# Will this change to a Trainium2 kernel pass its check?

The kernel runs 3 model parts in a row (siglip, confl, internlm) on the 8 cores of one Trainium2 chip. It is written with Tile and Bass and kept as a source tree under src/, which a build step joins into one file. The check builds it, runs it in the instruction-level simulator with the race detector on, and compares the outputs with a reference. The source before the change passes.

## The change

~~~diff
--- a/src/internlm/keys.py
+++ b/src/internlm/keys.py
@@ -1,15 +1,19 @@
 from src.internlm import plan
 GROUP = 8
 def chunk(nc, a, s, stream, c, banks):
-    t = nc.tensor
+    t, out = nc.tensor, a["kTc"][:, plan.KB * c : plan.KB * c + plan.KB, :]
+    raw, turned = out.rearrange("p b e -> p (b e)"), out.rearrange("p b (q r) -> p b q r", q=plan.KQ)
     t.wait_ge(*stream.at(plan.KEY[c]))
     for i in range(2):
         ps, n = a.b16(banks[i]), 2 * c + i
         if n > 1:
             t.wait_ge(s.kt_act, n - 1)
-        for b in range(GROUP):
-            x = t.transpose(ps[:, b * 128 : b * 128 + 128], a["kTc"][:, GROUP * n + b, :], a["ident"][:, :])
+        for r in range(GROUP):
+            lo = (GROUP * i + r) * 128
+            x = t.transpose(ps[:, r * 128 : r * 128 + 128], raw[:, lo : lo + 128], a["ident"][:, :])
         x.then_inc(s.kt_pe, 1)
-        nc.scalar.wait_ge(s.kt_pe, n + 1)
-        nc.scalar.copy(a["kTc"][:, GROUP * n : GROUP * n + GROUP, :].rearrange("p b s -> p (b s)"), ps).then_inc(s.kt_act, 1)
+    nc.scalar.wait_ge(s.kt_pe, 2 * c + 2)
+    for i in range(2):
+        src = a.b16(banks[i]).rearrange("p (r b q) -> p b q r", r=GROUP, b=plan.KB)
+        nc.scalar.copy(turned[:, :, :, GROUP * i : GROUP * i + GROUP], src).then_inc(s.kt_act, 1)
 
--- a/src/internlm/plan.py
+++ b/src/internlm/plan.py
@@ -1,18 +1,18 @@
 FIRST = 42
-KEY = (*range(FIRST, FIRST + 5), FIRST + 14, FIRST + 15, FIRST + 16)
-W = FIRST + 8
-VALS = (FIRST + 5, FIRST + 6, FIRST + 7, FIRST + 17)
+KEY = (*range(FIRST, FIRST + 6), FIRST + 7, FIRST + 15)
+VALS = (FIRST + 6, FIRST + 8, FIRST + 16, FIRST + 17)
+W = FIRST + 9
 WO = FIRST + 18
-KB, VB = 16, 32
+KB, KQ, VB = 16, 8, 32
 def vectors(vec, row, ins):
     for t in range(2):
         vec.add(f"ilm_g{t}", ins["internlm_g_a"][1024 * t : 1024 * t + 1024], 8)
     for n in ("cos", "sin"):
         row.add(n, ins[f"internlm_{n}"][0, :], starts=(0, 64))
 def keys(nc, a, stream, ins, chunks):
-    src = ins["internlm_k_past"].rearrange("b k s e -> s (b k) e")
+    src = ins["internlm_k_past"].rearrange("(c b) k (q r) e -> c (b k q) (r e)", b=KB, q=KQ)
     for c in chunks:
-        stream.load(nc.sync, KEY[c], a["kTc"][:, KB * c : KB * c + KB, :], src[:, KB * c : KB * c + KB, :])
+        stream.load(nc.sync, KEY[c], a["kTc"][:, KB * c : KB * c + KB, :].rearrange("p b e -> p (b e)"), src[c, :, :])
 def values(nc, a, stream, ins, c):
     src = ins["internlm_v_past"].rearrange("b k s e -> s (b k) e")
     stream.load(nc.sync, VALS[c], a[f"v{c}"][:, :, :], src[:, VB * c : VB * c + VB, :])
--- a/src/prologue.py
+++ b/src/prologue.py
@@ -30,24 +30,23 @@
 def later(nc, a, s, stream, ins):
     wait = lambda sem, n: nc.sync.wait_ge(sem, ARRIVE * n)
     wait(s.gat[0], 1)
-    iplan.keys(nc, a, stream, ins, range(2))
+    iplan.keys(nc, a, stream, ins, range(3))
     wait(s.sct[0][1], 2)
     nc.sync.wait_ge(s.vec_pe, 3)
-    iplan.keys(nc, a, stream, ins, range(2, 5))
+    iplan.keys(nc, a, stream, ins, range(3, 6))
     wait(s.sct[1][1], 2)
     iplan.values(nc, a, stream, ins, 0)
     wait(s.sct[0][1], 3)
+    iplan.keys(nc, a, stream, ins, range(6, 7))
+    wait(s.sct[1][1], 3)
     iplan.values(nc, a, stream, ins, 1)
-    wait(s.sct[1][1], 3)
-    iplan.values(nc, a, stream, ins, 2)
     wait(s.gat[1], 3)
     iplan.weights(nc, a, stream, ins)
-    iplan.keys(nc, a, stream, ins, range(5, 7))
-    wait(s.sct[1][1], 4)
     iplan.keys(nc, a, stream, ins, range(7, 8))
     wait(s.gat[1], 4)
+    iplan.values(nc, a, stream, ins, 2)
+    wait(s.sct[1][1], 6)
     iplan.values(nc, a, stream, ins, 3)
-    wait(s.gat[1], 6)
     iplan.last(nc, a, stream, ins)
 def columns(nc, a, s, vt, vc):
     vectors.columns(nc, a, vt, a["rowT"], a.f32(4, vt.w), (s.vec_in3, 16 * len(vt.loads)), s.vec_pe)
~~~

## Review

The diff renumbers and reshapes the key loads in src/internlm/plan.py, reorders them in src/prologue.py and changes the copy layout of kTc in src/internlm/keys.py. Where in src/ are kTc, kt_pe, kt_act, the value tiles and the keys functions defined, called and waited for?

~~~text
$ grep -rnE 'kTc|kt_pe|kt_act|keys\.|iplan\.|KEY\b|VALS|plan\.KB|plan\.VB|f?"v\{|"v[0-3]"' src
src/prologue.py:17:    iplan.vectors(vc, vt, ins)
src/prologue.py:33:    iplan.keys(nc, a, stream, ins, range(2))
src/prologue.py:36:    iplan.keys(nc, a, stream, ins, range(2, 5))
src/prologue.py:38:    iplan.values(nc, a, stream, ins, 0)
src/prologue.py:40:    iplan.values(nc, a, stream, ins, 1)
src/prologue.py:42:    iplan.values(nc, a, stream, ins, 2)
src/prologue.py:44:    iplan.weights(nc, a, stream, ins)
src/prologue.py:45:    iplan.keys(nc, a, stream, ins, range(5, 7))
src/prologue.py:47:    iplan.keys(nc, a, stream, ins, range(7, 8))
src/prologue.py:49:    iplan.values(nc, a, stream, ins, 3)
src/prologue.py:51:    iplan.last(nc, a, stream, ins)
src/schedule.py:22:    key = lambda c: keys.chunk(nc, a, s, stream, c, (4, 7))
src/schedule.py:81:    nc.tensor.wait_ge(s.kt_act, 6)
src/schedule.py:85:        keys.chunk(nc, a, s, stream, c, (2, 3))
src/schedule.py:87:    nc.tensor.wait_ge(s.kt_act, 10)
src/internlm/mix.py:12:        part, c = divmod(b, plan.VB)
src/internlm/mix.py:14:            t.wait_ge(*stream.at(plan.VALS[part]))
src/internlm/mix.py:15:        x = t.matmul(out[:, b, :], a[f"v{part}"][:, c, :], a["iPT"][:, b, :], start=False, stop=b == B - 1, skip_group_check=True)
src/internlm/plan.py:2:KEY = (*range(FIRST, FIRST + 5), FIRST + 14, FIRST + 15, FIRST + 16)
src/internlm/plan.py:4:VALS = (FIRST + 5, FIRST + 6, FIRST + 7, FIRST + 17)
src/internlm/plan.py:15:        stream.load(nc.sync, KEY[c], a["kTc"][:, KB * c : KB * c + KB, :], src[:, KB * c : KB * c + KB, :])
src/internlm/plan.py:18:    stream.load(nc.sync, VALS[c], a[f"v{c}"][:, :, :], src[:, VB * c : VB * c + VB, :])
src/internlm/scores.py:17:        x = t.matmul(out[:, b, :], a["kTc"][:, b, :], a["qI"][:, b, :], start=b == 0, stop=b == B - 1, skip_group_check=True)
src/internlm/qkv.py:24:    t.wait_ge(s.kt_act, 16)
src/internlm/keys.py:5:    t.wait_ge(*stream.at(plan.KEY[c]))
src/internlm/keys.py:9:            t.wait_ge(s.kt_act, n - 1)
src/internlm/keys.py:11:            x = t.transpose(ps[:, b * 128 : b * 128 + 128], a["kTc"][:, GROUP * n + b, :], a["ident"][:, :])
src/internlm/keys.py:12:        x.then_inc(s.kt_pe, 1)
src/internlm/keys.py:13:        nc.scalar.wait_ge(s.kt_pe, n + 1)
src/internlm/keys.py:14:        nc.scalar.copy(a["kTc"][:, GROUP * n : GROUP * n + GROUP, :].rearrange("p b s -> p (b s)"), ps).then_inc(s.kt_act, 1)
src/common/plan.py:46:    yield chain(94464, 102656, ("v0", BF, 128, 32, 128))
src/common/plan.py:47:    yield chain(102656, 110848, ("v1", BF, 128, 32, 128))
src/common/plan.py:48:    yield chain(112096, 128480, ("v2", BF, 128, 32, 128), ("v3", BF, 128, 32, 128))
src/common/plan.py:53:    yield chain(175584, SLAB, ("kTc", BF, 128, 128, 128))
src/common/sems.py:6:cv_act sent kt_pe kt_act il_pe il_dve il_act il_sq fold_dve il_fold
~~~

The grep answered where kTc, kt_pe, kt_act and the value tiles occur: src/common/plan.py lines 46-53 place v0 to v3 and kTc, and src/schedule.py lines 81 and 87 and src/internlm/qkv.py line 24 wait on kt_act. Which other tiles share the bytes of v0, v1, v2, v3 and kTc, and which comments or rules fix their lifetimes?

~~~text
$ cat -n src/common/plan.py | sed -n '1,80p'
1	from concourse import mybir
2	BF, F = mybir.dt.bfloat16, mybir.dt.float32
3	SLAB = 208896
4	def chain(o, end, *items):
5	    out = {}
6	    for name, dtype, *shape in items:
7	        n = 4 if dtype == F else 2
8	        for s in shape[1:]:
9	            n *= s
10	        out[name] = (o, shape, dtype)
11	        o += -(-n // 32) * 32
12	    assert o <= end, (items[0][0], o, end)
13	    return out
14	def constants():
15	    yield chain(0, 2176, ("ident", BF, 128, 128), ("sel", BF, 128, 2, 32), ("gsum", F, 128, 128), ("selg", BF, 4, 128),
16	                ("perm", BF, 128, 128), ("fold", F, 128, 32), ("ident32", F, 128, 128), ("junk", F, 128, 8), ("ones", F, 128, 1))
17	    yield chain(2176, 11072, ("biasA", BF, 128, 9), ("gainA", F, 128, 9), ("colC", BF, 128, 96), ("vecS", F, 128, 64),
18	                ("vecC", F, 128, 96), ("taps", F, 128, 17), ("brow", BF, 4, 8, 288), ("qkvb", F, 128, 6), ("biasL", BF, 128, 4, 256))
19	def owner():
20	    both = lambda name, dtype, n: ((name + "0", dtype, 128, n), (name + "1", dtype, 128, n))
21	    yield chain(11072, 22528, ("xown", F, 128, 2, 288), *both("xn", BF, 288), *both("tmp", F, 288), ("normO", BF, 128, 2, 256),
22	                *both("hsend", BF, 288), ("st", F, 128, 2, 6), ("mv", F, 128, 2, 2), ("tot", F, 128, 2, 4), ("nw", F, 128, 2, 2, 4),
23	                *both("y0_", BF, 288), *both("y1_", BF, 256), ("y2", BF, 128, 256))
24	def exchange():
25	    both = lambda name, *shape: ((name + "0", BF, *shape), (name + "1", BF, *shape))
26	    yield chain(22528, 55296, *both("hall", 128, 8, 288), *both("part", 128, 2, 1152), *both("recv", 128, 2, 1152), *both("hid", 128, 5, 256))
27	    yield chain(22528, 50176, ("h1", BF, 128, 9, 512), ("xnat", BF, 128, 4, 1152), ("xn1_0", BF, 128, 1152), ("xn1_1", BF, 128, 1152),
28	                ("st1", F, 128, 4, 3, 6), ("mv1", F, 128, 4, 2), ("nx1", F, 128, 2, 2), ("nw1", F, 128, 2, 2, 2), ("x64", BF, 64, 1152))
29	    yield chain(50176, 55296, ("y2all", BF, 128, 8, 256))
30	def scratch():
31	    yield chain(55296, 67776, ("qT", BF, 128, 2, 512), ("kT", BF, 128, 2, 512), ("V", BF, 128, 4, 144), ("P", BF, 128, 3, 512),
32	                ("PT", BF, 128, 2, 512), ("mixT", BF, 128, 2, 512), ("sm", F, 128, 4, 4))
33	    yield chain(55296, 67776, ("rowS", BF, 1, 5632))
34	    yield chain(67776, 86272, ("cs", BF, 128, 2, 4, 32), ("cexp", BF, 128, 8, 128), ("cosT", BF, 128, 512), ("sinT", BF, 128, 512),
35	                ("swap", BF, 128, 128), ("diag", BF, 128, 15, 128), ("uT", BF, 128, 526), ("qraw", BF, 128, 512), ("kraw", BF, 128, 512),
36	                ("vraw", BF, 128, 2, 256), ("rt", F, 128, 2, 256), ("sig", F, 128, 2, 256), ("cst", F, 128, 4, 6), ("cmv", F, 128, 4, 2),
37	                ("csq", F, 128, 2, 4), ("ctot", F, 128, 2, 4), ("cstall", F, 128, 8, 8), ("cn", BF, 128, 4, 128))
38	    yield chain(68288, 70336, ("inverse", BF, 128, 3, 128))
39	    yield chain(77536, 86272, ("rowL", BF, 4, 10, 256))
40	    yield chain(67776, 86272, ("it1", F, 128, 256), ("it2", F, 128, 128), ("rot", F, 128, 128), ("prod", F, 128, 256), ("vT", BF, 128, 128),
41	                ("vN", BF, 128, 128), ("qI", BF, 128, 128, 2), ("sT", F, 128, 256), ("im", F, 128, 4), ("isum", F, 128, 8),
42	                ("iP", F, 128, 2, 128), ("iPb", BF, 128, 2, 128), ("idiag", BF, 128, 2, 128), ("iPT", BF, 128, 128, 2), ("mixI", BF, 128, 256))
43	def weights():
44	    yield chain(86272, 94464, ("normS", BF, 128, 4, 288), ("normL", BF, 128, 8, 256))
45	    yield chain(94880, 128480, ("sw_qkv", BF, 128, 3, 9, 144), ("sw_o", BF, 128, 2, 1152), ("sw_up", BF, 128, 9, 538), ("sw_down", BF, 128, 5, 1152))
46	    yield chain(94464, 102656, ("v0", BF, 128, 32, 128))
47	    yield chain(102656, 110848, ("v1", BF, 128, 32, 128))
48	    yield chain(112096, 128480, ("v2", BF, 128, 32, 128), ("v3", BF, 128, 32, 128))
49	    yield chain(128480, 175584, ("cw_f1up", BF, 128, 8, 512), ("cw_f1down", BF, 128, 4, 1024), ("cw_qkv", BF, 128, 3, 8, 128), ("cw_o", BF, 128, 1, 1024),
50	                ("cw_pw1", BF, 128, 2, 8, 128), ("cw_pw2", BF, 128, 1, 1024), ("cw_f2up", BF, 128, 8, 512), ("cw_f2down", BF, 128, 4, 1024))
51	    yield chain(128480, 144864, ("iw_qkv", BF, 128, 16, 512))
52	    yield chain(144864, 153056, ("iw_o", BF, 128, 2, 2048))
53	    yield chain(175584, SLAB, ("kTc", BF, 128, 128, 128))
54	    yield chain(191968, 208352, ("rowT", BF, 1, 2048), ("sg_qkv", BF, 128, 3, 9, 144))
55	def tables():
56	    for part in (constants, owner, exchange, scratch, weights):
57	        yield from part()
~~~

The grep showed src/schedule.py lines 22, 81, 85 and 87 calling keys.chunk with banks (4, 7) and (2, 3) and waiting for kt_act 6 and 10. In which order do the engines run the chunks, and which instructions read or write PSUM banks 2, 3, 4 and 7 around them?

~~~text
$ cat -n src/schedule.py | sed -n '1,80p'
1	from concourse import mybir
2	from src import prologue
3	from src.common import outputs, own, plan, vectors
4	from src.common.arena import Arena
5	from src.common.sems import Sems
6	from src.common.stream import Stream
7	from src.common.warm import table, warm
8	from src.confl import attn, chain, conv, ff, tables
9	from src.confl import plan as cplan
10	from src.confl import qkv as cqkv
11	from src.internlm import keys, mix, scores, spread
12	from src.internlm import qkv as iqkv
13	from src.siglip import attn as sattn
14	from src.siglip import chain as schain
15	from src.siglip import ff as sff
16	from src.siglip import start
17	ACT = mybir.ActivationFunctionType
18	BF = mybir.dt.bfloat16
19	def blocks(nc, a, s, stream, vs, vc, vt, full):
20	    S, C = (lambda n: a["vecS"][:, vs.col[n] :]), (lambda n: a["vecC"][:, vc.col[n] :])
21	    C1 = lambda n: C(n)[:, 0:1]
22	    key = lambda c: keys.chunk(nc, a, s, stream, c, (4, 7))
23	    got = lambda h, k, factor: chain.collect(nc, a, s, h, k, factor)
24	    take = lambda h: chain.handover(nc, a, s, h, 1, 288)
25	    go = lambda h, k, n: chain.settle(nc, a, s, h, k, n)
26	    out = lambda h, k: own.launch(nc, a, s, h, k, 256)
27	    def finish():
28	        vectors.keep(nc, a.f32(7, vs.w), a["vecS"][:, 0 : vs.w], (s.vec_pe, 2), s.vec_dve)
29	        for eng in (nc.scalar, nc.vector, nc.tensor):
30	            eng.wait_ge(s.vec_dve, 1)
31	    start.run(nc, a, s, stream, S("b_q"), finish)
32	    sattn.run(nc, a, s, stream)
33	    table(nc, a, ACT.Gelu_apprx_tanh, 0)
34	    schain.collect(nc, a, s, 0)
35	    schain.settle(nc, a, s, 0)
36	    own.launch(nc, a, s, 0, 0, 288)
37	    nc.tensor.wait_ge(s.at_x, 4)
38	    tables.norms(nc, a, s, stream)
39	    nc.vector.wait_ge(s.tab_act, 11)
40	    nc.tensor.wait_ge(s.tab_act, 11)
41	    prologue.columns(nc, a, s, vt, vc)
42	    schain.collect(nc, a, s, 1)
43	    up_bias = a["vecS"][:, vs.col["b_up"] : vs.col["b_up"] + 4], S("b_up_t")
44	    sff.up(nc, a, s, stream, 0, up_bias, {0: lambda: schain.settle(nc, a, s, 1), 1: lambda: own.launch(nc, a, s, 1, 0, 288)})
45	    tables.expand(nc, a, s, stream, a["taps"])
46	    cqkv.clear(nc, a, s)
47	    sff.down(nc, a, s, stream, 0, {})
48	    sff.up(nc, a, s, stream, 1, up_bias, {3: lambda: take(0), 4: lambda: go(0, 1, 0)})
49	    sff.down(nc, a, s, stream, 1, {1: lambda: out(0, 1)})
50	    table(nc, a, ACT.Silu, 1)
51	    tables.turn(nc, a, s)
52	    up1 = lambda h, hooks: ff.up(nc, a, s, stream, h, "f1", 10 + 4 * h, 2, C("b_f1up"), cplan.F1UP, hooks)
53	    down1 = lambda h, hooks: ff.down(nc, a, s, stream, h, "f1", 10 + 4 * h, (24 + 4 * h, 18 + 4 * h, 6), cplan.F1DOWN, hooks)
54	    up1(0, {2: lambda: take(1), 3: lambda: go(1, 1, 0)})
55	    down1(0, {0: lambda: out(1, 1)})
56	    nc.tensor.wait_ge(s.tab_dve, 3)
57	    key(0)
58	    up1(1, {1: lambda: got(0, 2, 0.5), 2: lambda: go(0, 2, 1), 3: lambda: own.launch(nc, a, s, 0, 2, 256, False)})
59	    down1(1, {})
60	    cqkv.project(nc, a, s, stream, 0, 3, (26, 6), C1, {1: lambda: got(1, 2, 0.5), 2: lambda: go(1, 2, 1)})
61	    out(1, 2)
62	    cqkv.rotate(nc, a, s, 0)
63	    cqkv.project(nc, a, s, stream, 1, 3, (26, 6), C1)
64	    table(nc, a, ACT.Exp, 2)
65	    cqkv.rotate(nc, a, s, 1)
66	    for h in range(2):
67	        outputs.send(nc, s, full[0], a[f"y0_{h}"][:, :], h, s.yout0)
68	    attn.run(nc, a, s, stream, 8, 4, (32, 26, 6))
69	    table(nc, a, ACT.Sigmoid, 3)
70	    for h in range(2):
71	        got(h, 3, 1.0)
72	        go(h, 3, 2)
73	        out(h, 3)
74	    key(1)
75	    nc.tensor.wait_ge(s.dn_act, 30)
76	    nc.tensor.wait_ge(s.dn_dve, 10)
77	    conv.glu(nc, a, s, stream, 0, 4, C1)
78	    key(2)
79	    conv.glu(nc, a, s, stream, 1, 4, C1)
80	    table(nc, a, ACT.Silu, 4)
~~~

The grep showed src/prologue.py lines 33-51 issuing the key and value loads in a fixed order, with stream.load indexed by KEY and VALS. What are the definitions of load and at in the stream, and what order or count do they need?

~~~text
$ cat -n src/common/stream.py | sed -n '1,60p'
1	RING = 16
2	class Stream:
3	    def __init__(self, tc):
4	        self.ring = [tc.alloc_semaphore(f"load{i}") for i in range(RING)]
5	    def at(self, i):
6	        return self.ring[i % RING], 16 * (i // RING + 1)
7	    def load(self, eng, i, out, in_):
8	        if i >= RING:
9	            eng.wait_ge(self.ring[i % RING], 16 * (i // RING))
10	        eng.dma_start(out=out, in_=in_).then_inc(self.ring[i % RING], 16)
~~~

src/common/stream.py lines 1-10 show a ring of 16 semaphores where each load from 16 up waits for its predecessor in the slot. src/common/plan.py lines 53-54 place rowT and sg_qkv on kTc from byte 191968, so chunks 4 to 6 share bytes with them, and the new order loads chunks 5 and 6 earlier. What do the waits in src/prologue.py order, and which loads precede later()?

~~~text
$ cat -n src/prologue.py | sed -n '1,70p'
1	from src.common import consts, vectors
2	from src.common.exchange import ARRIVE
3	from src.confl import plan as cplan
4	from src.internlm import plan as iplan
5	from src.siglip import entry, qkv
6	from src.siglip import plan as splan
7	def first(nc, a, s, stream, ins, vs, vc, vt):
8	    splan.vectors(vs, ins)
9	    vectors.load(nc.scalar, vs, a["rowS"], s.vec_in)
10	    splan.load(nc, a, stream, ins)
11	    consts.make(nc, a, s)
12	    nc.sync.wait_ge(*stream.at(splan.WV))
13	    splan.load_rest(nc, a, s, stream, ins)
14	    pid = nc.sync.partition_id()
15	    cplan.load(nc, a, stream, ins, pid)
16	    cplan.vectors(vc, vt, ins, pid)
17	    iplan.vectors(vc, vt, ins)
18	    vectors.load(nc.sync, vt, a["rowT"], s.vec_in3)
19	    vectors.load_columns(nc.sync, vc, a["colC"], s.vec_in2)
20	    nc.tensor.wait_ge(s.con_dve, 1)
21	    ps, loaded = a.f32(7, vs.w), (s.vec_in, 16 * len(vs.loads))
22	    vectors.columns(nc, a, vs, a["rowS"], ps, loaded, s.vec_pe, slice(0, 18))
23	    nc.scalar.wait_ge(s.vec_pe, 1)
24	    nc.scalar.copy(a["biasA"][:, :], ps[:, 0:9])
25	    nc.scalar.copy(a["gainA"][:, :], ps[:, 9:18]).then_inc(s.col_act, 1)
26	    qkv.clear(nc, a, s)
27	    entry.residual_load(nc, a, s, ins, nc.gpsimd.partition_id())
28	    nc.tensor.wait_ge(s.col_act, 1)
29	    vectors.columns(nc, a, vs, a["rowS"], ps, loaded, s.vec_pe, slice(18, None))
30	def later(nc, a, s, stream, ins):
31	    wait = lambda sem, n: nc.sync.wait_ge(sem, ARRIVE * n)
32	    wait(s.gat[0], 1)
33	    iplan.keys(nc, a, stream, ins, range(2))
34	    wait(s.sct[0][1], 2)
35	    nc.sync.wait_ge(s.vec_pe, 3)
36	    iplan.keys(nc, a, stream, ins, range(2, 5))
37	    wait(s.sct[1][1], 2)
38	    iplan.values(nc, a, stream, ins, 0)
39	    wait(s.sct[0][1], 3)
40	    iplan.values(nc, a, stream, ins, 1)
41	    wait(s.sct[1][1], 3)
42	    iplan.values(nc, a, stream, ins, 2)
43	    wait(s.gat[1], 3)
44	    iplan.weights(nc, a, stream, ins)
45	    iplan.keys(nc, a, stream, ins, range(5, 7))
46	    wait(s.sct[1][1], 4)
47	    iplan.keys(nc, a, stream, ins, range(7, 8))
48	    wait(s.gat[1], 4)
49	    iplan.values(nc, a, stream, ins, 3)
50	    wait(s.gat[1], 6)
51	    iplan.last(nc, a, stream, ins)
52	def columns(nc, a, s, vt, vc):
53	    vectors.columns(nc, a, vt, a["rowT"], a.f32(4, vt.w), (s.vec_in3, 16 * len(vt.loads)), s.vec_pe)
54	    vectors.keep(nc, a.f32(4, vt.w), a["taps"][:, :], (s.vec_pe, 3), s.vec_dve)
55	    vectors.keep(nc, a["colC"][:, 0 : vc.w], a["vecC"][:, 0 : vc.w], (s.vec_in2, 16 * len(vc.loads)), s.vec_dve)
56	    for eng in (nc.scalar, nc.vector):
57	        eng.wait_ge(s.vec_dve, 3)
~~~

src/prologue.py lines 30-51 do not show who posts sct and gat, only that the counts are multiples of ARRIVE; rowT is loaded at line 18 and read at lines 52-53. src/schedule.py stopped at line 80, with key(1) and key(2) still waiting behind the exchange rounds. Where do the later key chunks, the rounds and the waits on kt_act 6 and 10 stand after that line?

~~~text
$ cat -n src/schedule.py | sed -n '80,140p'
80	    table(nc, a, ACT.Silu, 4)
81	    nc.tensor.wait_ge(s.kt_act, 6)
82	    conv.taps(nc, a, s)
83	    iqkv.angles(nc, a)
84	    for c in (3, 4):
85	        keys.chunk(nc, a, s, stream, c, (2, 3))
86	    conv.norm(nc, a, s, C1)
87	    nc.tensor.wait_ge(s.kt_act, 10)
88	    for j, h in enumerate((1, 0)):
89	        conv.project(nc, a, s, stream, h, (40 + 4 * j, 30 + 2 * j, 10 + 2 * j), {})
90	    nc.tensor.wait_ge(s.cv_dve, 4)
91	    for h in (1, 0):
92	        got(h, 4, 1.0)
93	        go(h, 4, 3)
94	        out(h, 4)
95	        key(6 - h)
96	    up2 = lambda j, h, hooks: ff.up(nc, a, s, stream, h, "f2", 18 + 4 * j, 5, C("b_f2up"), cplan.F2UP, hooks)
97	    down2 = lambda j, h, hooks, later=None: ff.down(nc, a, s, stream, h, "f2", 18 + 4 * j, (48 + 4 * j, 34 + 4 * j, 14), cplan.F2DOWN, hooks, later)
98	    for t in range(2):
99	        iqkv.fold(nc, a, s, stream, C(f"ilm_g{t}"), t)
100	    up2(0, 1, {})
101	    down2(0, 1, {})
102	    up2(1, 0, {3: lambda: got(1, 5, 0.5)})
103	    def last_norm():
104	        own.average(nc, a, s, 1, 5)
105	        chain.final(nc, a, s, 1, 5)
106	        spread.square(nc, a, s)
107	    def last_spread():
108	        spread.average(nc, a, s, 11)
109	        spread.normalize(nc, a, s)
110	    rest = []
111	    down2(1, 0, {0: last_norm, 2: last_spread}, rest)
112	    spread.launch(nc, a, s)
113	    nc.gpsimd.wait_ge(s.gat[1], 96)
114	    for send in rest:
115	        send()
116	    key(7)
117	    warm(nc, a, 16, 0)
118	def tail(nc, a, s, full):
119	    outputs.send(nc, s, full[2], a["y1_1"][:, :], 0, s.yout1)
120	    table(nc, a, ACT.Exp, 5)
121	    iqkv.project(nc, a, s, 6)
122	    iqkv.rotate(nc, a, s)
123	    scores.cached(nc, a, s, lambda: own.total(nc, a, s, 0, 5, 256))
124	    scores.softmax(nc, a, s, lambda: own.update(nc, a, s, 0, 5, 256, 0.5))
125	    nc.sync.wait_ge(s.yout0, 16 * 8)
126	    nc.sync.wait_ge(s.il_pe, 8)
127	    nc.sync.nop().then_inc(s.fin, 1)
128	    nc.scalar.wait_ge(s.yout1, 16 * 4)
129	    nc.scalar.nop().then_inc(s.fin1, 1)
130	    own.average(nc, a, s, 0, 5)
131	    chain.final(nc, a, s, 0, 5)
132	    nc.gpsimd.wait_ge(s.y_dve, 4)
133	    outputs.send(nc, s, full[1], a["y1_0"][:, :], 0, s.yout2)
134	def run(tc, ins, outs):
135	    nc = tc.nc
136	    ins = {n: t[(slice(None),) * len(t.shape)] for n, t in ins.items()}
137	    a = Arena(nc, plan.SLAB)
138	    for table in plan.tables():
139	        a.place(table)
140	    s, stream = Sems(tc), Stream(tc)
~~~

src/schedule.py lines 80-116 answered where the later chunks stand: chunks 3 and 4 in banks 2 and 3, chunks 5 to 7 in banks 4 and 7, with gpsimd waiting for gat[1] 96 at line 113. Open hazards: chunks 5 and 6 over sg_qkv, counts of sct[1][1] up to 6, PSUM banks, source layout. Who touches sg_qkv, sct, gat, the past keys and plan.W?

~~~text
$ grep -rnE 'sg_qkv|sct\b|gat\b|\bgat\[|ARRIVE|_past|plan\.W|\bW\b|rearrange\(.*=|rowT|def b16' src
src/prologue.py:2:from src.common.exchange import ARRIVE
src/prologue.py:12:    nc.sync.wait_ge(*stream.at(splan.WV))
src/prologue.py:18:    vectors.load(nc.sync, vt, a["rowT"], s.vec_in3)
src/prologue.py:31:    wait = lambda sem, n: nc.sync.wait_ge(sem, ARRIVE * n)
src/prologue.py:32:    wait(s.gat[0], 1)
src/prologue.py:34:    wait(s.sct[0][1], 2)
src/prologue.py:37:    wait(s.sct[1][1], 2)
src/prologue.py:39:    wait(s.sct[0][1], 3)
src/prologue.py:41:    wait(s.sct[1][1], 3)
src/prologue.py:43:    wait(s.gat[1], 3)
src/prologue.py:46:    wait(s.sct[1][1], 4)
src/prologue.py:48:    wait(s.gat[1], 4)
src/prologue.py:50:    wait(s.gat[1], 6)
src/prologue.py:53:    vectors.columns(nc, a, vt, a["rowT"], a.f32(4, vt.w), (s.vec_in3, 16 * len(vt.loads)), s.vec_pe)
src/schedule.py:113:    nc.gpsimd.wait_ge(s.gat[1], 96)
src/internlm/mix.py:2:from src.common.exchange import ARRIVE
src/internlm/mix.py:7:    out = ps.rearrange("p (g b) -> p b g", g=2)
src/internlm/mix.py:10:    t.matmul(ps, a["vN"][:, :], a["idiag"][:, :, :].rearrange("p g b -> p (g b)"), start=True, stop=False, skip_group_check=True)
src/internlm/mix.py:21:    t.wait_ge(*stream.at(plan.WO))
src/internlm/mix.py:34:    sem, rounds = ((s.sct[1][0], 7), (s.sct[1][1], 7), (s.conv, 2), (s.free, 2))[n]
src/internlm/mix.py:35:    return sem, ARRIVE * rounds
src/internlm/spread.py:26:    v.transpose(a["hsend1"][:, 0:256].rearrange("p (c t) -> p c t", c=8), xn.rearrange("p (q c) -> p c q", c=8)).then_inc(s.il_dve, 1)
src/internlm/spread.py:29:    exchange.gather(nc, s, a["hall1"][:, :, 0:256], a["hsend1"][:, 0:256], s.gat[1])
src/internlm/plan.py:3:W = FIRST + 8
src/internlm/plan.py:13:    src = ins["internlm_k_past"].rearrange("b k s e -> s (b k) e")
src/internlm/plan.py:17:    src = ins["internlm_v_past"].rearrange("b k s e -> s (b k) e")
src/internlm/plan.py:20:    lo, i = 0, W
src/internlm/plan.py:25:            stream.load(nc.sync, i, out, w[1024 * t : 1024 * t + 1024, :].rearrange("(p c) n -> p c n", c=8))
src/internlm/plan.py:29:    stream.load(nc.sync, WO, a["iw_o"][:, :, :], ins["internlm_w_o"].rearrange("(g p) n -> p g n", p=128))
src/internlm/scores.py:9:    out = ps.rearrange("p (g b) -> p b g", g=2)
src/internlm/scores.py:33:    v, sc = a.f32(3, 256).rearrange("p (g s) -> p g s", g=2), nc.scalar
src/internlm/scores.py:63:    d.tensor_copy(a["iPT"][:, :, :], pt.rearrange("p (g b) -> p b g", g=2)).then_inc(s.il_dve, 1)
src/internlm/qkv.py:3:from src.common.exchange import ARRIVE
src/internlm/qkv.py:12:        v.wait_ge(*stream.at(plan.W + 2 * i + t))
src/internlm/qkv.py:25:    t.wait_ge(s.gat[1], ARRIVE * arrived)
src/internlm/qkv.py:44:    by_group = lambda t: t.rearrange("p (g b) -> p g b", g=2)
src/common/tokens.py:2:    return hall[:, :, c * 32 : c * 32 + 32].rearrange("p r (u i) -> p u r i", u=2)
src/common/outputs.py:4:        out = full[256 * h : 256 * h + 256, w * g : w * g + w].rearrange("(u r i) w -> r u i w", u=2, r=8)
src/common/outputs.py:11:    view = lambda t: t.rearrange("(r p) c -> p r c", p=128)
src/common/arena.py:26:    def b16(self, i, n=1024):
(129 lines in all)
~~~

The listing was cut at 40 of 129 lines: it shows src/internlm/mix.py line 34 counting a seventh round on sct[1][1], and W used with offsets in src/internlm/qkv.py line 12, but no line with sg_qkv. Which code in src/siglip loads, reads or writes sg_qkv, and on which engines?

~~~text
$ grep -rnE 'sg_|sg\b|_qkv|\{x\}_|"sg"|"sw"' src/siglip
src/siglip/plan.py:19:        stream.load(nc.sync, WQ + i, a["sw_qkv"][:, i, :, :], rows(g(n), 9))
src/siglip/qkv.py:13:    t, w, ps, bias = nc.tensor, a["sw_qkv"], a.f32(0, 6), a["biasA"]
src/siglip/qkv.py:26:    nc.vector.tensor_tensor(a["sg_qkv"][:, i, :, :], a["sw_qkv"][:, i, :, :], gain, ALU.mult).then_inc(s.fold_w, 1)
src/siglip/qkv.py:31:        x = nc.scalar.activation(a["sg_qkv"][:, 1, c, :], a["sw_qkv"][:, 1, c, :], ACT.Copy, scale=a["gainA"][:, c : c + 1])
src/siglip/qkv.py:37:    t, h1, w = nc.tensor, a["h1"], a["sg_qkv"]
src/siglip/qkv.py:62:    t, h1, w = nc.tensor, a["h1"], a["sg_qkv"]
~~~

src/siglip/qkv.py answered: sg_qkv is written by vector at line 26 and scalar at line 31, and aliased in tensor code at lines 37 and 62. Where are those qkv functions called relative to columns(), and which code increments sct and gat, waits on their rounds, and thereby decides whether sct[1][1] reaches 6 and is ordered before round 7?

~~~text
$ grep -rnE '\bqkv\.[a-z]+\(|s\.sct|s\.gat|^ARRIVE|def (scatter|gather|collect|launch|handover|settle|send|arrived)|exchange\.[a-z]+\(' src
src/prologue.py:26:    qkv.clear(nc, a, s)
src/prologue.py:32:    wait(s.gat[0], 1)
src/prologue.py:34:    wait(s.sct[0][1], 2)
src/prologue.py:37:    wait(s.sct[1][1], 2)
src/prologue.py:39:    wait(s.sct[0][1], 3)
src/prologue.py:41:    wait(s.sct[1][1], 3)
src/prologue.py:43:    wait(s.gat[1], 3)
src/prologue.py:46:    wait(s.sct[1][1], 4)
src/prologue.py:48:    wait(s.gat[1], 4)
src/prologue.py:50:    wait(s.gat[1], 6)
src/schedule.py:113:    nc.gpsimd.wait_ge(s.gat[1], 96)
src/internlm/mix.py:32:        exchange.scatter(nc, s, flat(a["recv1"])[:, cols].unsqueeze(1), part[:, cols].unsqueeze(1), arrival(s, n)[0])
src/internlm/mix.py:34:    sem, rounds = ((s.sct[1][0], 7), (s.sct[1][1], 7), (s.conv, 2), (s.free, 2))[n]
src/internlm/mix.py:38:def collect(nc, a, s):
src/internlm/spread.py:27:def launch(nc, a, s):
src/internlm/spread.py:29:    exchange.gather(nc, s, a["hall1"][:, :, 0:256], a["hsend1"][:, 0:256], s.gat[1])
src/internlm/qkv.py:25:    t.wait_ge(s.gat[1], ARRIVE * arrived)
src/common/outputs.py:1:def send(nc, s, full, src, h, sem):
src/common/outputs.py:7:def send_blocks(nc, s, every, src, sem):
src/common/mlp.py:7:    t.wait_ge(s.gat[h], ARRIVE * arrived)
src/common/mlp.py:45:def scatter(nc, a, s, h, u, D, copies):
src/common/mlp.py:48:    exchange.scatter(nc, s, a[f"recv{h}"][:, u : u + 1, 0:D], a[f"part{h}"][:, u : u + 1, 0:D], s.sct[h][u])
src/common/own.py:11:        t.wait_ge(s.sct[h][u], ARRIVE * (k + 1))
src/common/own.py:50:def launch(nc, a, s, h, k, W, hold=True):
src/common/own.py:52:    exchange.gather(nc, s, a[f"hall{h}"][:, :, 0:W], a[f"hsend{h}"][:, 0:W], s.gat[h])
src/common/own.py:54:        nc.gpsimd.wait_ge(s.gat[h], ARRIVE * (k + 1))
src/common/exchange.py:1:ARRIVE = 16
src/common/exchange.py:2:def gather(nc, s, out, src, sem):
src/common/exchange.py:4:def scatter(nc, s, out, src, sem):
src/confl/chain.py:4:def collect(nc, a, s, h, k, factor):
src/confl/chain.py:7:def handover(nc, a, s, h, k, Ws):
src/confl/chain.py:23:def settle(nc, a, s, h, k, n):
src/confl/conv.py:14:    t.wait_ge(s.gat[h], ARRIVE * arrived)
src/confl/conv.py:42:    exchange.gather(nc, s, a["cstall"][:, :, :], mv[:, :, :].rearrange("p t z -> p (t z)"), s.conv)
src/confl/qkv.py:12:    t.wait_ge(s.gat[h], ARRIVE * arrived)
src/siglip/chain.py:3:def collect(nc, a, s, h):
src/siglip/chain.py:6:def settle(nc, a, s, h):
src/siglip/start.py:8:            qkv.scale(nc, a, s, stream, 0)
src/siglip/start.py:16:            qkv.scale(nc, a, s, stream, 2)
src/siglip/start.py:17:        qkv.keys(nc, a, s, pair)
(45 lines in all)
~~~

src/common/own.py line 11 waits on sct[h][u] for round k+1 and src/common/mlp.py line 48 scatters with it. It was cut at 40 of 45, so sg_qkv callers stay open. Which siglip code calls the qkv functions, and how do AP helpers in src/common/arena.py make the views?

~~~text
$ grep -rnE '\bqkv\.[a-z]+|siglip import|siglip\.[a-z]+ import|def (b16|f32|__getitem__|place)|bitcast|return self|\.ap\(|as_strided|AP\(' src
src/prologue.py:5:from src.siglip import entry, qkv
src/prologue.py:6:from src.siglip import plan as splan
src/prologue.py:26:    qkv.clear(nc, a, s)
src/schedule.py:13:from src.siglip import attn as sattn
src/schedule.py:14:from src.siglip import chain as schain
src/schedule.py:15:from src.siglip import ff as sff
src/schedule.py:16:from src.siglip import start
src/common/arena.py:13:    def place(self, table):
src/common/arena.py:22:    def __getitem__(self, name):
src/common/arena.py:23:        return self.t[name]
src/common/arena.py:24:    def f32(self, i, n=512):
src/common/arena.py:25:        return self.bank[i][:, 0:n]
src/common/arena.py:26:    def b16(self, i, n=1024):
src/common/arena.py:27:        return self.bank[i][:, :].bitcast(BF16)[:, 0:n]
src/common/stream.py:6:        return self.ring[i % RING], 16 * (i // RING + 1)
src/common/rsqrt.py:8:    v.tensor_scalar(y.bitcast(I32), nx.bitcast(I32), -0.5, float(MAGIC - (1 << 30)), ALU.mult, ALU.add)
src/build.py:72:            return self.name, self.prefix + name
src/build.py:181:    def place(name):
src/siglip/ff.py:3:from src.siglip import plan
src/siglip/ff.py:4:from src.siglip.config import D, FF, K
src/siglip/chain.py:2:from src.siglip.config import EPS, W
src/siglip/start.py:1:from src.siglip import entry, plan, qkv
src/siglip/start.py:8:            qkv.scale(nc, a, s, stream, 0)
src/siglip/start.py:13:            qkv.scale_k(nc, a, s, stream)
src/siglip/start.py:16:            qkv.scale(nc, a, s, stream, 2)
src/siglip/start.py:17:        qkv.keys(nc, a, s, pair)
src/siglip/start.py:18:    qkv.fold(nc, a, s, stream)
src/siglip/start.py:19:    qkv.biases(nc, a, s, rows)
src/siglip/start.py:20:    qkv.keep(nc, a, s)
src/siglip/start.py:21:    qkv.values(nc, a, s)
src/siglip/attn.py:2:from src.siglip import plan
src/siglip/attn.py:3:from src.siglip.config import D, DH
src/siglip/plan.py:1:from src.siglip.config import DH
src/siglip/qkv.py:2:from src.siglip import plan
src/siglip/qkv.py:3:from src.siglip.config import DH, HEADS, K, QKV, SCALE
src/siglip/entry.py:3:from src.siglip.config import EPS, K, W
~~~

The grep answered: src/siglip/start.py lines 8-21 is where qkv.scale to qkv.values run, and src/schedule.py line 31 runs start before columns at line 41, and arena.py line 27 gives b16 as a bitcast bank. The layout hazard remains: does src/internlm/scores.py, which uses kTc at line 17, expect each cached key as column s of block b?

~~~text
$ cat -n src/internlm/scores.py | sed -n '1,64p'
1	from concourse import mybir
2	from src.internlm.config import B, SCALE
3	ALU = mybir.AluOpType
4	ACT = mybir.ActivationFunctionType
5	AX = mybir.AxisListType
6	LATE = 96
7	def cached(nc, a, s, hook):
8	    t, ps = nc.tensor, a.f32(2, 256)
9	    out = ps.rearrange("p (g b) -> p b g", g=2)
10	    t.wait_ge(s.il_dve, 2)
11	    for b in range(B):
12	        if b == LATE:
13	            t.wait_ge(s.il_dve, 3)
14	            for g in range(2):
15	                x = t.matmul(fresh(a)[:, g : g + 1], a["prod"][:, g * B : g * B + B], a["ones"][:, 0:1], start=True, stop=True, skip_group_check=True)
16	            x.then_inc(s.il_pe, 1)
17	        x = t.matmul(out[:, b, :], a["kTc"][:, b, :], a["qI"][:, b, :], start=b == 0, stop=b == B - 1, skip_group_check=True)
18	    x.then_inc(s.il_pe, 1)
19	    nc.scalar.wait_ge(s.il_pe, 6)
20	    nc.scalar.copy(a["sT"][:, :], ps).then_inc(s.il_act, 1)
21	    t.wait_ge(s.il_act, 1)
22	    t.transpose(a.b16(6, B), a["vT"][:, :], a["ident"][:, :]).then_inc(s.il_pe, 1)
23	    nc.scalar.wait_ge(s.il_pe, 7)
24	    nc.scalar.copy(a["vN"][:, :], a.b16(6, B)).then_inc(s.il_act, 1)
25	    t.wait_ge(s.il_act, 2)
26	    for g in range(2):
27	        x = t.transpose(a.f32(3, 256)[:, g * 128 : g * 128 + 128], a["sT"][:, g * 128 : g * 128 + 128], a["ident32"][:, :])
28	    x.then_inc(s.il_pe, 1)
29	    hook()
30	def fresh(a):
31	    return a.bank[1][:, 256:258]
32	def softmax(nc, a, s, gap):
33	    v, sc = a.f32(3, 256).rearrange("p (g s) -> p g s", g=2), nc.scalar
34	    d, m, sn, t = nc.vector, a["im"], fresh(a), a["isum"]
35	    d.wait_ge(s.il_pe, 8)
36	    d.tensor_reduce(m[:, 0:2], v, AX.X, ALU.max)
37	    d.drain()
38	    d.tensor_tensor(m[:, 0:2], m[:, 0:2], sn, ALU.max)
39	    d.drain()
40	    d.tensor_scalar(m[:, 2:4], m[:, 0:2], -SCALE, None, ALU.mult).then_inc(s.il_dve, 1)
41	    sc.wait_ge(s.il_dve, 4)
42	    for g in range(2):
43	        sc.activation(a["iP"][:, g, :], v[:, g, :], ACT.Exp, bias=m[:, 2 + g : 3 + g], scale=SCALE, accum_out=t[:, g : g + 1])
44	        x = sc.activation(t[:, 2 + g : 3 + g], sn[:, g : g + 1], ACT.Exp, bias=m[:, 2 + g : 3 + g], scale=SCALE)
45	    x.then_inc(s.il_act, 1)
46	    gap()
47	    d.wait_ge(s.il_act, 4)
48	    d.tensor_tensor(t[:, 4:6], t[:, 0:2], t[:, 2:4], ALU.add)
49	    d.drain()
50	    d.reciprocal(t[:, 6:8], t[:, 4:6])
51	    d.drain()
52	    for g in range(2):
53	        x = d.tensor_scalar(a["iPb"][:, g, :], a["iP"][:, g, :], t[:, 6 + g : 7 + g], None, ALU.mult)
54	    x.then_inc(s.il_dve, 1)
55	    for g in range(2):
56	        d.tensor_scalar(a["idiag"][:, g, :], a["ident"][:, :], t[:, 2 + g : 3 + g], t[:, 6 + g : 7 + g], ALU.mult, ALU.mult)
57	    nc.tensor.wait_ge(s.il_dve, 5)
58	    pt = a.b16(4, 256)
59	    for g in range(2):
60	        x = nc.tensor.transpose(pt[:, g * 128 : g * 128 + 128], a["iPb"][:, g, :], a["ident"][:, :])
61	    x.then_inc(s.il_pe, 1)
62	    d.wait_ge(s.il_pe, 9)
63	    d.tensor_copy(a["iPT"][:, :, :], pt.rearrange("p (g b) -> p b g", g=2)).then_inc(s.il_dve, 1)
~~~

scores.py line 17 answered: block b of kTc is the stationary operand, with e on partitions and s in columns, matching the turned view. Still open is whether the views build: src groups (b k q), and the copies take four-dimensional access patterns. What do the libraries say about grouping in rearrange and limits on the number of dimensions?

~~~text
$ grep -rnE 'def rearrange|(not|non).?(contiguous|mergeable)|[Cc]annot (merge|group|flatten)|(max|most|up to|exceed|limit)[^.]{0,30}(dims|dimensions|free dim)|MAX_.*DIM|len\((ap|self\.ap|.*\.ap)\) *(<=|>)' lib/concourse
(library or docs, not printed)
~~~

The last result did not settle the view limits. What does the check say of the changed kernel?

## Verdict

1. The change loads each key chunk with partitions (b k q) and free (r e), transposes per r, and lets two strided scalar copies restore kTc as [e, b, s]. Loads are renumbered and moved.
2. In place: each copy still writes half of the chunk's elements, formerly 8 whole blocks, now 8 of every 16 columns across all 16 blocks. Both now follow kt_pe 2c+2, after all 16 transposes. Tensor's waits on kt_act (n-1) are for copies of earlier chunks, so no cycle appears; bank counts stay.
3. Layout: column (q r) is 16q + r, natural s, as scores.py line 17 and the unchanged values require.
4. Memory: chunk 5 starts at 175584 + 5*4096 = 196064, on sg_qkv (plan.py line 54). Its users run in start (start.py lines 8-21), before columns on tensor; vec_pe 3 covers it. Chunk 6 follows on the same queue. Chunk 2 ends at 187872, below rowT at 191968, so it may go earlier.
5. Values 0 to 3 are not earlier than before on the queue's rounds.
6. sct[1][1] 6 is round k=5 (own.py line 11, k+1); mix.py line 34 makes round 7, so 6 is reached. Round 7 likely follows gat[1] 6 (internlm/qkv.py line 25).
7. Ring: issue order is 42 to 60 ascending; W stays symbolic (internlm/qkv.py line 12).
8. Open: whether (b k q) groups and the four-dimensional copy build; k is likely 1, and b and q merge in both views. The weightiest risk, step 4, is closed; the kernel likely passes.

Forecast: passes.

## The check

~~~text
tile_stack_siglip_confl_internlm.py: 41 modules, 1430 lines
Relative error of output 0 in the simulator: 3.649e-03
Relative error of output 1 in the simulator: 4.975e-03
Relative error of output 2 in the simulator: 6.490e-03
1 passed
~~~

## What the pass rests on

The check printed 1 passed with relative errors up to 6.490e-03, so the views build and the waits suffice. The scalar wait on kt_pe 2c+2 is the candidate for the wait that safety rests most on, because each copy now writes across the whole chunk. What are the exact lines of src/internlm/keys.py as they now stand around that wait?

~~~text
$ cat -n src/internlm/keys.py | sed -n '1,20p'
1	from src.internlm import plan
2	GROUP = 8
3	def chunk(nc, a, s, stream, c, banks):
4	    t, out = nc.tensor, a["kTc"][:, plan.KB * c : plan.KB * c + plan.KB, :]
5	    raw, turned = out.rearrange("p b e -> p (b e)"), out.rearrange("p b (q r) -> p b q r", q=plan.KQ)
6	    t.wait_ge(*stream.at(plan.KEY[c]))
7	    for i in range(2):
8	        ps, n = a.b16(banks[i]), 2 * c + i
9	        if n > 1:
10	            t.wait_ge(s.kt_act, n - 1)
11	        for r in range(GROUP):
12	            lo = (GROUP * i + r) * 128
13	            x = t.transpose(ps[:, r * 128 : r * 128 + 128], raw[:, lo : lo + 128], a["ident"][:, :])
14	        x.then_inc(s.kt_pe, 1)
15	    nc.scalar.wait_ge(s.kt_pe, 2 * c + 2)
16	    for i in range(2):
17	        src = a.b16(banks[i]).rearrange("p (r b q) -> p b q r", r=GROUP, b=plan.KB)
18	        nc.scalar.copy(turned[:, :, :, GROUP * i : GROUP * i + GROUP], src).then_inc(s.kt_act, 1)
~~~

The lines answered: line 15 is one wait on kt_pe 2c+2 ahead of both copies at line 18. The patch moves it into the loop as kt_pe 2c+i+1, so each copy still waits for its own bank. Does the first copy then meet the tensor engine's later reads of the same chunk of kTc?

The wait at keys.py line 15 holds the first copy until all 16 transposes have read the raw chunk. With kt_pe 2c+i+1 each copy still waits for its own PSUM bank, as before the change, but copy 0 writes columns of every block b, including the raw bytes from element 1024 of the chunk on, which the transposes of i=1 read. Nothing then orders that scalar write with those tensor reads, so the race detector should report a race on kTc.

~~~diff
--- a/src/internlm/keys.py
+++ b/src/internlm/keys.py
@@ -12,8 +12,8 @@
             lo = (GROUP * i + r) * 128
             x = t.transpose(ps[:, r * 128 : r * 128 + 128], raw[:, lo : lo + 128], a["ident"][:, :])
         x.then_inc(s.kt_pe, 1)
-    nc.scalar.wait_ge(s.kt_pe, 2 * c + 2)
     for i in range(2):
+        nc.scalar.wait_ge(s.kt_pe, 2 * c + i + 1)
         src = a.b16(banks[i]).rearrange("p (r b q) -> p b q r", r=GROUP, b=plan.KB)
         nc.scalar.copy(turned[:, :, :, GROUP * i : GROUP * i + GROUP], src).then_inc(s.kt_act, 1)
 
~~~

Data race: a RaceCondition on kTc between a scalar copy of a key chunk and a tensor transpose of the second half of the same chunk, likely in chunk 0.

~~~text
tile_stack_siglip_confl_internlm.py: 41 modules, 1430 lines
E   concourse.bass_interp.WorkerRaceCondition: Worker process crashed during simulation: 1 (exit code 1), 2 (exit code 1), 3 (exit code 1), 4 (exit code 1), 5 (exit code 1), 6 (exit code 1), 7 (exit code 1), 8 (exit code 1)
E   Worker 1 raised bass_rust.RaceCondition: Single-core race (core 0)
E   WRITE(timed_kernel/kTc_210) without proper synchronization with prior op READ(timed_kernel/kTc_210) which is PE instruction #640, but this WRITE is only synchronized with PE instructions through #639.
E   Prior Instruction I-1790 :  PE Matmult out=[dt.bfloat16@bank7_set:[[1024, 128], [1, 128]]] in=[dt.bfloat16@timed_kernel/ident_94_set:[[128, 128], [1, 128]], dt.bfloat16@timed_kernel/kTc_210_set+1024:[[16384, 128], [1, 128]]] start_tensor_calc=True stop_tensor_calc=True is_transpose=True tile_size=(128, 128) tile_position=(0, 0)  layer=timed_kernel
E   Current Instruction I-1799 : ACT TensorCopy wait:S[kt_pe]>=1 out=[dt.bfloat16@timed_kernel/kTc_210_set:[[16384, 128], [16, 128], [1, 8]]] in=[dt.bfloat16@bank4_set:[[1024, 128], [1, 128], [128, 8]]]  update:S[kt_act]++1 layer=timed_kernel
E   Prior READ AP: PhysicalAccessPattern(ap=[[16384, 128], [1, 128]], offset=1024, dtype=dt.bfloat16, dynamic_ap_info=None, memref='timed_kernel/kTc_210', memsetref='timed_kernel/kTc_210_set', shape_register=None, bass_ap=None)
E   Current WRITE AP: PhysicalAccessPattern(ap=[[16384, 128], [16, 128], [1, 8]], offset=0, dtype=dt.bfloat16, dynamic_ap_info=None, memref='timed_kernel/kTc_210', memsetref='timed_kernel/kTc_210_set', shape_register=None, bass_ap=None)
E   Shadow view of prior READ:1130
E   Shadow view of current WRITE:1139
E   Prior Instruction Traceback:
E     File "test_sim_stack_siglip_confl_internlm.py", line 1161, in test_tile_stack_siglip_confl_internlm
E       _rtest()
E     File "test_sim_stack_siglip_confl_internlm.py", line 867, in test_tile_stack_siglip_confl_internlm
E       _ret = tile_stack_siglip_confl_internlm_kernel(tc, ins, outs)
E     File "src/main.py:6, in tile_stack_siglip_confl_internlm_kernel
E       schedule__run(tc, ins, outs)
E     File "src/schedule.py:148, in schedule__run
E       schedule__blocks(nc, a, s, stream, vs, vc, vt, full)
E     File "src/schedule.py:57, in schedule__blocks
E       key(0)
E     File "src/schedule.py:22, in <lambda>
E       key = lambda c: internlm_keys__chunk(nc, a, s, stream, c, (4, 7))
E     File "src/internlm/keys.py:13, in internlm_keys__chunk
E       x = t.transpose(ps[:, r * 128 : r * 128 + 128], raw[:, lo : lo + 128], a["ident"][:, :])
E   Current Instruction Traceback:
E     File "test_sim_stack_siglip_confl_internlm.py", line 1161, in test_tile_stack_siglip_confl_internlm
E       _rtest()
E     File "test_sim_stack_siglip_confl_internlm.py", line 867, in test_tile_stack_siglip_confl_internlm
E       _ret = tile_stack_siglip_confl_internlm_kernel(tc, ins, outs)
E     File "src/main.py:6, in tile_stack_siglip_confl_internlm_kernel
E       schedule__run(tc, ins, outs)
E     File "src/schedule.py:148, in schedule__run
E       schedule__blocks(nc, a, s, stream, vs, vc, vt, full)
E     File "src/schedule.py:57, in schedule__blocks
E       key(0)
E     File "src/schedule.py:22, in <lambda>
E       key = lambda c: internlm_keys__chunk(nc, a, s, stream, c, (4, 7))
E     File "src/internlm/keys.py:18, in internlm_keys__chunk
E       nc.scalar.copy(turned[:, :, :, internlm_keys__GROUP * i : internlm_keys__GROUP * i + internlm_keys__GROUP], src).then_inc(s.kt_act, 1)
E   caused by RuntimeError: in instruction I-1799: OpDebugInfo(OpDebugInfoData { op_name: None, tensorizer_id: None, filename: Some("tile_stack_siglip_confl_internlm.py"), lineno: Some(970), bass_funcname: Some("internlm_keys__chunk"), kernel_name: Some("test_tile_stack_siglip_confl_internlm:timed_kernel"), 
E   (The other workers' errors are in this exception's `raised`, and on stderr.)
1 failed
~~~

## Why

In src/internlm/keys.py, each scalar copy now writes into every block of its kTc chunk, including raw bytes that the transposes of both halves read. The single scalar wait on kt_pe 2c+2 (line 15) puts both copies after all 16 transposes of the chunk. With that wait split into kt_pe 2c+i+1, the run raised RaceCondition: in chunk 0 the first copy, waiting for kt_pe 1, wrote kTc from offset 0 across the chunk, unordered with a transpose reading at offset 1024. The runs do not isolate the moved loads or the count sct[1][1] 6; the pass covers them together. In these versions, the copies into kTc held where their kt_pe count covered the transposes reading the bytes they overwrite, and failed where it stopped short.

Read before the verdict: src/common/plan.py:1-80, src/schedule.py:1-80, src/common/stream.py:1-60, src/prologue.py:1-70, src/schedule.py:80-140, src/internlm/scores.py:1-64.
